# Will this change to a Trainium2 kernel pass its check?

The kernel runs 3 model parts in a row (falcon, hunyuan, whisper) on the 8 cores of one Trainium2 chip. It is written with Tile and Bass and kept as a source tree under src/, which a build step joins into one file. The check builds it, runs it in the instruction-level simulator with the race detector on, and compares the outputs with a reference. The source before the change passes.

## The change

~~~diff
--- a/src/common/layout.py
+++ b/src/common/layout.py
@@ -36,7 +36,7 @@
     wmod345=R0, p=R4, cpt=R4 + 4096, mix2=R4 + 7168, mix2T=R4 + 9984, q2=R4 + 12096, x2b=R4 + 13632, csq=R4 + 15744,
     qc=R5, cT=R5 + 3072, x2rows=R5 + 5184, rall=R5 + 8000, x2tok=R5 + 11072, cAll=R3,
     w_up=R1, part=R1 + 16896, w_down=R0, gate=R0 + 16896, hid=R0 + 22528,
-    t4=R4, o=R4 + 5632, xb=R4 + 7168, u3=R4 + 17856, recv=R2, outg=R2 + 16896,
+    t4=R4, o=R4 + 5632, xb=R4 + 7168, u3=R4 + 17856, recv0=R1 + 25344, outg0=R1 + 28160, recv=R2, outg=R2 + 16896,
 )
 EARLY = [(E1, R2 - 1568), (E2, E3)]
 HUNYUAN_KEPT = [(E3, SHARED[0])]
@@ -47,7 +47,7 @@
     xot=(1, 2), mxt=(3,), acc=(0, 1, 2),
     cacc=(0, 1), cs=(3, 4, 7, 3, 0, 1, 4, 7), css=(2,), ctp=(5,), cpv=(6,), m2t=(2,), coacc=(0, 1, 7),
     mean=(3,), var=(4,), gps=(6, 7, 6), bps=(5,), xps=(6, 7),
-    up=(0, 1, 2, 3, 4, 5), dn=(0, 1, 2, 3, 4, 0, 1, 2, 3, 4, 0, 1, 2, 3, 4, 0, 1, 0),
+    up=(0, 1, 2, 3, 4, 5), dn=(6, 7, 6, 0, 1, 2) + (0, 1) * 6,
 )
 WHISPER = dict(
     mem0=R2, mem1=R2 + 2560, mem2=R2 + 5120,
@@ -55,7 +55,7 @@
 )
 WHISPER_EARLY = [(E1, R2), (E2, E3), (R4 + 9280, R4 + 17856)]
 WHISPER_BESIDE = [(R3, E2), (R1 + 7680, R1 + 16896), (R5, R5 + 11072), (R4 + 17856, R0), (R0 + 31744, R5),
-                  (R1 + 25344, R3), (R0 + 16896, R0 + 22528)]
+                  (R0 + 16896, R0 + 22528), (R2 + 16896, R2 + 19712)]
 WHISPER_BEHIND = [(R1 + 16896, R1 + 25344), (R0 + 26368, R0 + 31744), (R0 + 12800, R0 + 16896), (R4, R4 + 9280),
                   (R2 + 12800, R2 + 16896), (R2 + 19712, R1)]
 WHISPER_KEPT = WHISPER_BESIDE + WHISPER_BEHIND
@@ -90,10 +90,11 @@
     ffn = _of(HUNYUAN, w_up=16896, part=8448, w_down=16896, gate=5632, hid=9216, t4=6336, xb=2112, u3=4608,
               recv=33792, cAll=16896, rall=3072, x2tok=2112)
     _apart("whisper's first weights beside hunyuan's ffn", ffn + HUNYUAN_KEPT + WHISPER_EARLY)
-    down = _of(HUNYUAN, part=8448, w_down=16896, hid=9216, t4=5632, o=2112, recv=33792, x2tok=2112)
+    down = _of(HUNYUAN, part=8448, w_down=16896, hid=9216, t4=5632, o=2112, recv0=5632, recv=16896, x2tok=2112)
+    down.append((R2 + 19712, R2 + 33792))
     down += _of(WHISPER, memT=7680)
     _apart("whisper's first stages beside hunyuan's down projection", down + HUNYUAN_KEPT + WHISPER_EARLY + WHISPER_BESIDE)
     late = _of(WHISPER, memT=7680, w_up=12800, w_down=12800, w_coO=2560, w_coC=1280)
-    outg = (HUNYUAN["outg"], HUNYUAN["outg"] + 2816)
+    outg = (HUNYUAN["outg0"], HUNYUAN["outg0"] + 2816)
     _apart("whisper's x beside its own tiles", late + WHISPER_KEPT + WHISPER_EARLY + [outg])
 
--- a/src/hunyuan/ffn.py
+++ b/src/hunyuan/ffn.py
@@ -63,7 +63,7 @@
             copy(nc, ACT, part[:, cols], d)
             if cols.stop == D:
                 how = dict(rearrange="R p (S n) -> S p R n", sizes={"n": SL})
-                k.exchange.broadcast(k.recv[tt][:], part[:], "down", **how)
+                k.exchange.broadcast(k.recv[tt][:], part[:], "down" if tt else "sent", **how)
         return out
     def tile(self, tt):
         with self.k.nc.named_scope(f"down_tile{tt}"):
@@ -79,7 +79,7 @@
             nc.vector.tensor_tensor(t4[:, 1, :], t4[:, 0, :], k.gsl[:], ALU.mult)
             nc.vector.tensor_tensor(o[:], t4[:, 1, :], k.x2tok[:, tt, :], ALU.add)
             if tt == 0:
-                k.outg[tt].share(k.exchange, o[:], "down")
+                k.outg[tt].share(k.exchange, o[:], "sent")
                 k.outg[tt].store(nc.sync, k.out[block(tt), :])
             else:
                 k.outg[tt].to_rank0(k.exchange, o[:], own=True, group="down")
--- a/src/hunyuan/plan.py
+++ b/src/hunyuan/plan.py
@@ -65,7 +65,9 @@
     k.rall = k.at("rall", [128, 8, OWN], F32)
     k.x2tok = k.at("x2tok", [128, NT, SL], BF)
     k.cAll = [k.at("cAll", [128, 8, KT, HALF], BF, plus=8448 * hf) for hf in range(2)]
-    k.exchange.open(Block([k.m345, *k.cAll, k.rall, k.x2tok], 7))
+    k.recv = [k.at("recv0", [128, 8, SL], BF)]
+    k.outg = [Rows(k.at("outg0", [128, 8, SL], BF))]
+    k.exchange.open(Block([k.m345, *k.cAll, k.rall, k.x2tok, k.recv[0], k.outg[0]], 9))
     k.x2T = k.xpT
     alloc_cross(k)
     q2 = [cq_group(k, 0)]
@@ -106,7 +108,7 @@
     turn_mix2(k, 8, KT)
     warm_pe(k, 1, 4)
     co_part(k, accs, 8, KT)
-def ffn_up(k, meanwhile, load_next):
+def ffn_up(k, down, meanwhile, load_next):
     nc = k.nc
     centre(k)
     meanwhile[0]()
@@ -129,10 +131,16 @@
     own_gate(k)
     load_next()
     up_first(k, {4: lambda: residual_rows(k)})
-    for ht in range(HT):
-        up_second(k, ht)
+    up_second(k, 0)
+    up_second(k, 1)
+    down.tile(0)
+    up_second(k, 2)
+    up_second(k, 3)
+    up_second(k, 4)
+    down.finish(0)
+    up_second(k, 5)
 def down_tiles(k):
-    k.recv = [k.at("recv", [128, 8, SL], BF, plus=2816 * i) for i in range(NT)]
-    k.outg = [Rows(k.at("outg", [128, 8, SL], BF, plus=2816 * i)) for i in range(NT)]
-    return [*k.recv, *k.outg]
+    k.recv += [k.at("recv", [128, 8, SL], BF, plus=2816 * i) for i in range(1, NT)]
+    k.outg += [Rows(k.at("outg", [128, 8, SL], BF, plus=2816 * i)) for i in range(1, NT)]
+    return [*k.recv[1:], *k.outg[1:]]
 
--- a/src/schedule.py
+++ b/src/schedule.py
@@ -24,12 +24,12 @@
     hunyuan.to_x1(h)
     hunyuan.to_x2(h, lambda: load_ahead(w))
     pieces = [lambda: turn_ahead(w, 0), lambda: [turn_ahead(w, f) for f in (1, 2)]]
-    hunyuan.ffn_up(h, pieces, load_next=lambda: load_whisper(w))
+    down = Down(h)
+    hunyuan.ffn_up(h, down, pieces, load_next=lambda: load_whisper(w))
     tiles = [*hunyuan.down_tiles(h), *whisper.receive_tiles(w)]
-    program.exchange.open(Block(tiles, 13 + 20))
+    program.exchange.open(Block(tiles, 11 + 20))
     whisper.take_rows(w, h.outg[0])
     whisper.start(w)
-    down = Down(h)
     whisper.to_x1(w, down)
     whisper.to_cross_mix(w, down)
     whisper.to_output(w)
--- a/src/whisper/plan.py
+++ b/src/whisper/plan.py
@@ -48,75 +48,71 @@
     k.bg = background(k)
     k.bg.units.update(down.units)
     run, warm = k.bg.run, lambda n, bank=4: keep_warm(k, n, bank)
-    down.tile(0)
     down.tile(1)
     k.lnA, out = feature_columns(k, k.rowsA, "lnA", "lnA", F32)
     out()
     qkv_bias(k)
-    down.finish(0)
     load_rest(k)
-    down.tile(2)
-    down.finish(1)
     more_constants(k)
-    down.tile(3)
     ln1_normalize(k)
-    run("D40 D41")
+    run("D20 D21")
     ln1_transpose(k)
-    run("D42")
+    run("D22")
     out = residual_columns(k)
     project_qkv(k, 0)
     project_qkv(k, 1)
     out()
-    down.finish(2)
+    down.finish(1)
     evacuate_qk(k)
     swap_c(k)
     project_qkv(k, 2)
     self_transposes(k)
-    run("k_bias K00")
+    run("D30")
     self_scores(k, 0)
     self_scores(k, 1)
     evacuate_v(k)
-    run("K01 D50")
+    run("D31 D32")
     self_softmax(k, 0)
     self_softmax(k, 1)
     self_mix_transpose(k, (0, 1))
     self_mix(k, (0, 1))
     gather_mixO(k)
-    run("D51 K10")
+    run("D40 D41")
+    down.finish(2)
     self_transposes_c(k)
-    run("D52")
+    run("D42")
     self_scores(k, 2)
-    run("K11 M0")
+    run("D50")
     self_softmax(k, 2)
-    run("K20")
+    run("D51")
     self_mix_transpose(k, (2,))
     self_mix(k, (2,))
     gather_mixC(k)
     row_tables(k)
     late_constants(k)
-    run("K21 T30 T31")
+    run("D52 k_bias K00 K01")
     down.finish(3)
     down.store(1, 2, 3)
-    run("own K30")
+    run("own K10")
     k.res1 = residual(k, k.xb, 4, 0, "res1")
-    o_projection(k, lambda: run("K31"), lambda: run("T40"))
+    o_projection(k, lambda: run("K11"), lambda: run("M0"))
 def to_cross_mix(k, down):
     bg, run, warm = k.bg, k.bg.run, lambda n, bank: keep_warm(k, n, bank)
-    run("norms T41")
+    run("norms K20")
     down.finish(4)
-    run("M2 K40")
+    run("T30 K21")
     fold_cq(k)
     down.finish(5)
     down.store(4, 5)
     bg.loads += late_weights(k)
-    run("K41 T50")
+    run("T31 T40")
     spread_cq(k)
-    run("T51")
+    run("K30 K31 M2 T41")
     swap_k(k, 0, 4)
     down.settle()
-    run("v_bias K50")
+    run("T50 T51")
     cross_q(k)
-    run("K51 M4", load=False)
+    run("K40 K41 K50 K51 M4 v_bias", load=False)
     swap_cq(k)
     cross_q_tiles(k)
     bg.settle()
~~~

## Review

The change moves row tile 0 of the down projection into ffn_up, with new buffers recv0 and outg0 and the group sent. Which offsets lie at R1 + 25344 to R1 + 33792 in the layout file, and which tiles are placed there?

~~~text
$ cat -n src/common/layout.py | sed -n '1,80p'
1	KB = 1024
2	END = 207 * KB + 512
3	SHARED = (209920, END)
4	FALCON = dict(
5	    w_up0=0, w_up1=16 * KB,
6	    x_late=0,
7	    h_in=16 * KB,
8	    w_o=32 * KB,
9	    mix_in=48 * KB,
10	    outbuf=32 * KB,
11	    own=76 * KB,
12	    h2=64 * KB,
13	    x2=80 * KB,
14	    mix_src=88 * KB,
15	    x=92 * KB, xn=100 * KB, h=108 * KB, w_qkv=124 * KB, v=148 * KB, ka=153 * KB, qa=161 * KB, pt=169 * KB,
16	    mix=181 * KB, junk=182 * KB,
17	    w_up2=92 * KB, w_up3=108 * KB, w_down1=124 * KB, w_down2=140 * KB, recv=156 * KB, part=168 * KB,
18	    rest=181 * KB,
19	)
20	FALCON_KEPT = [(189 * KB, SHARED[0])]
21	FALCON_BANKS = dict(acc=(0, 1), s0=(2,), s1=(3,), st=(4,), pv=(6, 7))
22	R4 = 0
23	R0 = R4 + 24640
24	R5 = R0 + 32768
25	E1 = R5 + 13824
26	R2 = E1 + 21440
27	R1 = R2 + 34144
28	R3 = R1 + 30976
29	E2 = R3 + 16896
30	E3 = E2 + 23904
31	HUNYUAN = dict(
32	    wmod01=R2, bm01r=R2 + 11264, wqkv=R2 + 16896, bqkvr=R2 + 28512, cond=R2 + 29568, hrows=R2 + 29920,
33	    bqkv=R2 - 1056, sq=R2 - 1568, ss=R2 - 1184, hT=R2, zn=R2 + 30048, wmod2=R3 + 9856, z=R3 + 5632,
34	    w_o=R1, w_cq=R0, w_co=R2, qT=R4, kT=R4 + 3072, V=R4 + 6144, pt=R4 + 8288, mix=R4 + 22112,
35	    memx=R3, wckv=R5 + 8192,
36	    wmod345=R0, p=R4, cpt=R4 + 4096, mix2=R4 + 7168, mix2T=R4 + 9984, q2=R4 + 12096, x2b=R4 + 13632, csq=R4 + 15744,
37	    qc=R5, cT=R5 + 3072, x2rows=R5 + 5184, rall=R5 + 8000, x2tok=R5 + 11072, cAll=R3,
38	    w_up=R1, part=R1 + 16896, w_down=R0, gate=R0 + 16896, hid=R0 + 22528,
39	    t4=R4, o=R4 + 5632, xb=R4 + 7168, u3=R4 + 17856, recv=R2, outg=R2 + 16896,
40	)
41	EARLY = [(E1, R2 - 1568), (E2, E3)]
42	HUNYUAN_KEPT = [(E3, SHARED[0])]
43	HUNYUAN_BANKS = dict(
44	    condT=(5,), modps=(6, 7, 3), b01ps=(5,), bqkvps=(6,), turnh=(4,), turnv=(0,),
45	    tp=(4, 5, 6, 7),
46	    se=(0, 1, 2, 0, 1, 5), s=(0, 1), st=(2, 4), row=(7,), pv=(6,),
47	    xot=(1, 2), mxt=(3,), acc=(0, 1, 2),
48	    cacc=(0, 1), cs=(3, 4, 7, 3, 0, 1, 4, 7), css=(2,), ctp=(5,), cpv=(6,), m2t=(2,), coacc=(0, 1, 7),
49	    mean=(3,), var=(4,), gps=(6, 7, 6), bps=(5,), xps=(6, 7),
50	    up=(0, 1, 2, 3, 4, 5), dn=(0, 1, 2, 3, 4, 0, 1, 2, 3, 4, 0, 1, 2, 3, 4, 0, 1, 0),
51	)
52	WHISPER = dict(
53	    mem0=R2, mem1=R2 + 2560, mem2=R2 + 5120,
54	    memT=R1, w_up=R0, w_down=R2, w_coO=R0 + 22528, w_coC=R0 + 25088,
55	)
56	WHISPER_EARLY = [(E1, R2), (E2, E3), (R4 + 9280, R4 + 17856)]
57	WHISPER_BESIDE = [(R3, E2), (R1 + 7680, R1 + 16896), (R5, R5 + 11072), (R4 + 17856, R0), (R0 + 31744, R5),
58	                  (R1 + 25344, R3), (R0 + 16896, R0 + 22528)]
59	WHISPER_BEHIND = [(R1 + 16896, R1 + 25344), (R0 + 26368, R0 + 31744), (R0 + 12800, R0 + 16896), (R4, R4 + 9280),
60	                  (R2 + 12800, R2 + 16896), (R2 + 19712, R1)]
61	WHISPER_KEPT = WHISPER_BESIDE + WHISPER_BEHIND
62	WHISPER_BANKS = dict(
63	    lnA=(5,), hT=(7, 5), b_qkv=(2,), xres=(3,), qk=(6,), v=(7,),
64	    qkT=(5,), qkcT=(7,), s=(6, 5, 7), sPT=(6,), smix=(5,),
65	    ahead=(2, 0, 1), memT=(0, 1), kv=(2, 3, 4), kv_late=(6, 7),
66	    x=(5, 6), gram=(7,),
67	    cqrows=(0,), cqgb=(5,), cq=(7,), cqT=(7,), cqcT=(5,),
68	    cs=(0, 3), PT=(0, 3, 1, 4), norm=(0,), co=(2,), coc=(5,),
69	    upgb=(4,), x2t=(7,), up=(0, 1, 2, 3, 4), dn=(7, 5, 0), ln3=(6,), red=(4,),
70	)
71	def _apart(what, spans):
72	    spans = sorted(spans)
73	    for (_, end), (start, _) in zip(spans, spans[1:]):
74	        assert end <= start, (what, end, start)
75	def _of(places, **sizes):
76	    return [(places[key], places[key] + size) for key, size in sizes.items()]
77	def check():
78	    for kept in (FALCON_KEPT, HUNYUAN_KEPT + EARLY, WHISPER_KEPT + WHISPER_EARLY):
79	        _apart("spans of a layer", kept + [SHARED])
80	    down = _of(FALCON, w_up0=32 * KB, outbuf=32 * KB, h2=12 * KB, own=3 * KB, x2=8 * KB, w_down1=32 * KB,
~~~

The layout gives R1 + 25344 up to R3 = R1 + 30976 as a 5632-byte gap behind part (R1 + 16896, 8448 bytes); w_o lies at R1 with an unprinted size. How does the Hunyuan plan order its exchange blocks?

~~~text
$ cat -n src/hunyuan/plan.py | sed -n '1,80p'
1	from src.common.base import ACTF, ALU, BF, F32, block
2	from src.common.evacuate import spread
3	from src.common.exchange import Block
4	from src.common.handover import Rows
5	from src.common.weights import Weight, rows_apart
6	from src.hunyuan.attention import self_attention
7	from src.hunyuan.config import D, E, H, HALF, HID, HT, KT, M_TXT, NT, OWN, SL
8	from src.hunyuan.context import warm_pe
9	from src.hunyuan.cross import (
10	    alloc_cross, co_part, cq_group, cq_norm, cross_scores, cross_turn, cross_values, text_share, turn_mix2,
11	)
12	from src.hunyuan.ffn import alloc_ffn, prepare_up, up_first, up_second
13	from src.hunyuan.mod import mod_finish, mod_matvec, plan_wmod
14	from src.hunyuan.norm2 import centre, deviation, gate_rows, own_gate, residual_rows, split_gate
15	from src.hunyuan.oproj import o_group, residual_base, square, turn_mix
16	from src.hunyuan.qkv import plan_wqkv
17	from src.hunyuan.vectors import plan_early_vectors, turn_vectors
18	def plan_first(k):
19	    k.wm01, plan_m01 = plan_wmod(k, "wmod01", 0, 22 * 128, pieces=2)
20	    vectors = plan_early_vectors(k)
21	    plan = [vectors[0:2], plan_m01[0:1], plan_m01[1:2], plan_m01[2:], vectors[2:], plan_wqkv(k)]
22	    return 3.0, lambda: k.stream.section("hunyuan", plan)
23	def take_rows(k, outbuf, stored):
24	    k.x = [outbuf[t // 2].view(D, 4 * (t % 2), 4) for t in range(NT)]
25	    k.x_stored = stored
26	def open_first(k, outbuf):
27	    k.Kall = k.keep("Kall", [128, 8, 2, M_TXT], BF, "early")
28	    k.Vall = k.keep("Vall", [128, 8, 2, 2, E + 1], BF, "early")
29	    k.mixg = [k.keep(f"mixg{hf}", [HALF, 8, SL], BF, "early") for hf in range(2)]
30	    k.m2, k.m345 = (k.keep(f"mall{n}", [128, 8, n]) for n in (11, 33))
31	    k.exchange.open(Block([k.m2, k.Kall, k.Vall, *k.mixg, outbuf], 7))
32	    text_share(k)
33	def to_self_attention(k):
34	    k.cols = [block(j) for j in range(33)]
35	    part2 = k.keep("part2", [128, 11])
36	    def second():
37	        mod_matvec(k, k.wm2, k.cols[0:KT], part2[:])
38	        k.exchange.broadcast(k.m2[:], part2[:], "sent", repeat="R p t -> S p R t")
39	    self_attention(k, second, lambda: turn_vectors(k))
40	def load_w_co(k, store):
41	    k.stream.after_arrival("w_co", [], k.mixg[1][:])
42	    store()
43	    k.wco = square(k, "w_co", rows_apart)
44	    k.stream.section("w_co", [k.wco.loads()])
45	def to_x1(k):
46	    nc = k.nc
47	    nc.scalar.preload_act_table_set("natural_log_exp_and_others")
48	    k.xpT = k.keep("xpT", [128, KT, OWN])
49	    k.x1T = k.keep("x1T", [128, KT, OWN], F32, "early")
50	    k.x1b = k.keep("x1b", [128, KT, OWN], BF, "early")
51	    k.mixT = k.keep("mixT", [128, KT, OWN], BF, "early")
52	    k.u = k.ring("u", [128, 4, OWN], F32, 2, "early")
53	    mod_finish(k, k.m2[:], k.modT[:, 0:KT], k.vecT[:, 0:KT])
54	    residual_base(k)
55	    turn_mix(k, 0)
56	    turn_mix(k, 1)
57	    for g in range(0, KT, 4):
58	        o_group(k, g)
59	def to_x2(k, load_next):
60	    nc = k.nc
61	    k.rstd = k.keep("rstd", [128, OWN])
62	    k.qc = k.at("qc", [E, H, OWN], BF)
63	    k.cT = k.at("cT", [128, 2, KT, HALF], BF)
64	    k.x2rows = k.at("x2rows", [OWN, D], BF)
65	    k.rall = k.at("rall", [128, 8, OWN], F32)
66	    k.x2tok = k.at("x2tok", [128, NT, SL], BF)
67	    k.cAll = [k.at("cAll", [128, 8, KT, HALF], BF, plus=8448 * hf) for hf in range(2)]
68	    k.exchange.open(Block([k.m345, *k.cAll, k.rall, k.x2tok], 7))
69	    k.x2T = k.xpT
70	    alloc_cross(k)
71	    q2 = [cq_group(k, 0)]
72	    b0 = k.vcol["b_co"]
73	    nc.vector.tensor_tensor(k.x1T[:], k.x1T[:], spread(k.vecT[:, b0:b0 + KT], OWN), ALU.add)
74	    q2.append(cq_group(k, 1))
75	    cq_norm(k, 0, q2[0])
76	    q2.append(cq_group(k, 2))
77	    cq_norm(k, 1, q2[1])
78	    p, pt = [cross_scores(k, 0)], []
79	    q2.append(cq_group(k, 3))
80	    cq_norm(k, 2, q2[2])
~~~

Which tiles, banks and counts does the down projection use, and which steps do tile and finish hold?

~~~text
$ cat -n src/hunyuan/ffn.py | sed -n '1,80p'
1	from src.common.base import ALU, AXX, BF, ENG, F32, block
2	from src.common.evacuate import ACT, copy, gelu, hi_lo
3	from src.common.ordering import scoped
4	from src.common.tensor import accumulate
5	from src.common.topology import arms
6	from src.hunyuan.config import D, HALF, HT, KT, NT, SL
7	def alloc_ffn(k):
8	    k.hid = k.at("hid", [128, HT, NT, 128], BF)
9	    k.u3 = k.ring("u3", [128, 8, HALF], F32, 3)
10	    k.t4 = k.ring("t4", [128, 4, SL], F32, 2)
11	    k.o = k.ring("o", [128, SL], BF, NT)
12	@scoped
13	def prepare_up(k, k0, k1):
14	    nc = k.nc
15	    if k0 == 0:
16	        s3 = k.s3 = k.keep("s3", [128, KT, 2], BF)
17	        hi_lo(nc, s3[:, :, 0], s3[:, :, 1], k.modT[:, KT:2 * KT])
18	        k.bps = k.bank("bps", [128, HT, 2], F32)
19	        k.bup = k.keep("bup", [128, HT])
20	    for kt in range(k0, k1):
21	        w, s, last = k.wup.row(kt), k.s3[:, kt, :], kt == KT - 1
22	        accumulate(nc, [(k.bps[:, ht, :], w[:, block(ht)], s, ht == 0 and kt == 0, last) for ht in range(HT)])
23	        nc.vector.tensor_scalar(k.wup.row(kt), k.wup.row(kt), k.modT[:, 2 * KT + kt:2 * KT + kt + 1], None, ALU.mult)
24	    if k1 == KT:
25	        nc.vector.tensor_reduce(k.bup[:], k.bps[:], AXX, ALU.add)
26	        nc.vector.tensor_tensor(k.bup[:], k.bup[:], k.vecT[:, k.vcol["b_up"]:k.vcol["b_up"] + HT], ALU.add)
27	def up_matmul(k, up, hf, ht, kts=None):
28	    k.wup.stationary(k.nc, up[:], lambda kt: k.cAll[hf][:, :, kt, :], block(ht), kts)
29	def up_finish(k, up, hf, ht):
30	    nc = k.nc
31	    u = k.u3.next()
32	    nc.vector.tensor_tensor(u[:], up[:], k.rall[:, :, HALF * hf:HALF * hf + HALF], ALU.mult)
33	    dst = k.hid[:, ht, 3 * hf:3 * hf + 3, :].rearrange("p i (r j) -> p r i j", r=8)
34	    gelu(nc, dst, u[:].rearrange("p r (i j) -> p r i j", j=16), k.bup[:, ht:ht + 1])
35	@scoped
36	def up_first(k, meanwhile):
37	    ups = [k.bank("up", [128, 8, HALF], F32) for ht in range(HT)]
38	    for kt in range(KT):
39	        for ht in range(HT):
40	            up_matmul(k, ups[ht], 0, ht, [kt])
41	        if kt in meanwhile:
42	            meanwhile[kt]()
43	    for ht in range(HT):
44	        up_finish(k, ups[ht], 0, ht)
45	@scoped
46	def up_second(k, ht):
47	    up = k.bank("up", [128, 8, HALF], F32)
48	    up_matmul(k, up, 1, ht)
49	    up_finish(k, up, 1, ht)
50	class Down:
51	    def __init__(self, k):
52	        self.k, self.parts = k, {}
53	        self.units = {f"D{tt}{c}": (lambda tt=tt, c=c: self.chunk(tt, c)) for tt in range(NT) for c in range(3)}
54	    def chunk(self, tt, c):
55	        k, nc = self.k, self.k.nc
56	        if c == 0:
57	            at = ("part", 2816 * tt) if tt < 3 else ("recv", 2816 * (tt - 3))
58	            self.parts[tt] = k.at(at[0], [128, D], BF, "part", plus=at[1])
59	        part, cols = self.parts[tt], slice(512 * c, min(512 * c + 512, D))
60	        d = k.bank("dn", [128, 512], F32)[:, 0:cols.stop - cols.start]
61	        k.wdn.moving(nc, d, lambda ht: k.hid[:, ht, tt, :], cols)
62	        def out():
63	            copy(nc, ACT, part[:, cols], d)
64	            if cols.stop == D:
65	                how = dict(rearrange="R p (S n) -> S p R n", sizes={"n": SL})
66	                k.exchange.broadcast(k.recv[tt][:], part[:], "down", **how)
67	        return out
68	    def tile(self, tt):
69	        with self.k.nc.named_scope(f"down_tile{tt}"):
70	            for c in range(3):
71	                self.chunk(tt, c)()
72	    def finish(self, tt):
73	        k, nc = self.k, self.k.nc
74	        with nc.named_scope(f"down_finish{tt}"):
75	            r, o, t4 = k.recv[tt], k.o.next(), k.t4.next()
76	            nc.vector.tensor_tensor(t4[:], r[:, 0:4, :], r[:, 4:8, :], ALU.add)
77	            nc.vector.tensor_tensor(t4[:, 0:2, :], t4[:, 0:2, :], t4[:, 2:4, :], ALU.add)
78	            nc.vector.tensor_tensor(t4[:, 0, :], t4[:, 0, :], t4[:, 1, :], ALU.add)
79	            nc.vector.tensor_tensor(t4[:, 1, :], t4[:, 0, :], k.gsl[:], ALU.mult)
80	            nc.vector.tensor_tensor(o[:], t4[:, 1, :], k.x2tok[:, tt, :], ALU.add)
~~~

Plan line 68 opens a block with a count of 7 that becomes 9, and the source uses groups sent and down. What do open, broadcast and the count do in the exchange file?

~~~text
$ cat -n src/common/exchange.py | sed -n '1,80p'
1	from concourse import bass
2	from contextlib import ExitStack
3	from typing import NamedTuple, Sequence
4	from src.common.base import CHIP, NC
5	from src.common.topology import address_of, arms, mask_of, reaching
6	class Block(NamedTuple):
7	    tiles: list
8	    slots: int
9	class Move(NamedTuple):
10	    lanes: Sequence
11	    pieces: list
12	    @staticmethod
13	    def of(lanes, src, to):
14	        return Move(lanes, [(src, to)])
15	def arrivals(plan, rank):
16	    moves = [move for sender in range(NC) for move in plan(sender)]
17	    return sum(len(m.lanes) for m in moves if any(to == rank for _, dsts in m.pieces for to, _ in dsts))
18	class Group:
19	    def __init__(self, slot):
20	        self.slot, self.due, self.sources = slot, dict.fromkeys(range(NC), 0), {r: [] for r in range(NC)}
21	    def sent(self, rank, count, aps):
22	        self.due[rank] += count
23	        self.sources[rank] += aps
24	class Exchange:
25	    def __init__(self, tc, stack):
26	        self.tc, self.nc = tc, tc.nc
27	        self.cc = self.block = None
28	        stack.push(self._leave)
29	    def _leave(self, failed, *_):
30	        if failed is None:
31	            self.close()
32	    def open(self, block):
33	        self.close()
34	        self.block = ExitStack()
35	        opened = self.tc.collective(replica_groups=CHIP, sems=block.slots, shared_outs=[t[:] for t in block.tiles])
36	        self.cc = self.block.enter_context(opened)
37	        self.slots, self.groups = list(self.cc.sems), {}
38	    def close(self):
39	        if self.block is not None:
40	            for name in self.groups:
41	                self.settle(name)
42	            self.block.close()
43	        self.block = None
44	    def slot(self):
45	        return self.slots.pop(0)
46	    def _group(self, name):
47	        if name is None:
48	            return None, {}
49	        if name not in self.groups:
50	            self.groups[name] = Group(self.slot())
51	        return self.groups[name], dict(local_sem=self.groups[name].slot)
52	    def broadcast(self, out, src, group=None, alone=False, **pattern):
53	        slot = self.slot()
54	        group, local = self._group(group)
55	        count = self.cc.remote_dma_broadcast_einops(out, src, remote_sem=slot, **pattern, **local)
56	        for rank in range(NC) if group else ():
57	            group.sent(rank, self.nc.gpsimd.remote_dma_broadcast_local_sem_inc, [src])
58	        self.cc.wait_inc(slot, count, acquire=[out], block_collective=alone)
59	    def send(self, slot, plan, group=None, then=None, engines=()):
60	        group, local = self._group(group)
61	        seen = set()
62	        for arm, rank in arms(self.tc, *engines):
63	            taken, moves, sources = 0, [], []
64	            for lanes, pieces in plan(rank):
65	                mask = mask_of(lanes)
66	                assert not mask & taken, (rank, lanes)
67	                taken |= mask
68	                aimed = []
69	                for src, dsts in pieces:
70	                    to = [(dst, address_of(arm, core, lanes)) for core, dst in dsts]
71	                    aimed.append(([src], [bass.Dst(dst, rid=pa.rid, pnc=pa.pnc, write_sem=slot.sem) for dst, pa in to]))
72	                    sources.append(src)
73	                if len(aimed) == 1:
74	                    moves.append(bass.RemoteDMATransfer(dma_engine_mask=mask, srcs=aimed[0][0], dsts=aimed[0][1]))
75	                else:
76	                    how = dict(pieces=aimed, alu_op=bass.HOSTGEN_ALU_COPY)
77	                    moves.append(bass.RemoteDMATransfer(dma_engine_mask=mask, **how))
78	            if moves:
79	                self.cc.remote_dma_fused(moves, **local)
80	            if rank not in seen and group:
~~~

The first 80 lines of the Hunyuan plan ended inside to_x2. Which broadcasts and which order of steps does the rest hold, and what does ffn_up free or load?

~~~text
$ cat -n src/hunyuan/plan.py | sed -n '80,140p'
80	    cq_norm(k, 2, q2[2])
81	    p.append(cross_scores(k, 1))
82	    pt.append(cross_turn(k, 0, p[0]))
83	    wm345, plan_m345 = plan_wmod(k, "wmod345", 33 * 128, 33 * 128)
84	    k.wup = Weight(k, "w_up", rows_apart(k.ins["w_up"]), KT, HID, 3)
85	    k.stream.after_arrival("wm345", [*plan_m345, *k.wup.loads()], k.Vall[:])
86	    p.append(cross_scores(k, 2))
87	    cross_values(k, 0, pt[0])
88	    cq_norm(k, 3, q2[3])
89	    pt.append(cross_turn(k, 1, p[1]))
90	    p.append(cross_scores(k, 3))
91	    cross_values(k, 1, pt[1])
92	    pt.append(cross_turn(k, 2, p[2]))
93	    warm_pe(k, 2, 2)
94	    turn_mix2(k, 0, 5)
95	    cross_values(k, 2, pt[2])
96	    pt.append(cross_turn(k, 3, p[3]))
97	    accs = [k.bank("coacc", [128, 4, OWN], F32) for _ in range(3)]
98	    co_part(k, accs, 0, 5)
99	    load_next()
100	    cross_values(k, 3, pt[3])
101	    turn_mix2(k, 5, 8)
102	    part345 = k.keep("part345", [128, 33])
103	    mod_matvec(k, wm345, k.cols, part345[:])
104	    k.exchange.broadcast(k.m345[:], part345[:], "sent", repeat="R p t -> S p R t")
105	    co_part(k, accs, 5, 8)
106	    turn_mix2(k, 8, KT)
107	    warm_pe(k, 1, 4)
108	    co_part(k, accs, 8, KT)
109	def ffn_up(k, meanwhile, load_next):
110	    nc = k.nc
111	    centre(k)
112	    meanwhile[0]()
113	    for k0, k1 in ((0, 3), (3, KT)):
114	        k.exchange.broadcast(k.cAll[0][:, :, k0:k1, :], k.cT[:, 0, k0:k1, :], "sent", repeat="R p m t -> S p R m t")
115	    deviation(k)
116	    k.exchange.broadcast(k.rall[:], k.rstd[:], "sent", repeat="R p t -> S p R t")
117	    k.exchange.broadcast(k.cAll[1][:], k.cT[:, 1, :, :], "sent", repeat="R p m t -> S p R m t")
118	    k.wdn = Weight(k, "w_down", rows_apart(k.ins["w_down"]), HT, D, 2)
119	    k.stream.after_arrival("w_down", k.wdn.loads(), k.rall[:])
120	    nc.scalar.preload_act_table(ACTF.Gelu_apprx_tanh)
121	    alloc_ffn(k)
122	    mod_finish(k, k.m345[:, :, 0:2 * KT], k.modT[:, KT:3 * KT], k.vecT[:, KT:3 * KT])
123	    prepare_up(k, 0, KT)
124	    mod_finish(k, k.m345[:, :, 2 * KT:3 * KT], k.modT[:, 3 * KT:4 * KT], k.vecT[:, 3 * KT:4 * KT])
125	    split_gate(k)
126	    meanwhile[1]()
127	    for g in (0, 4, 8):
128	        gate_rows(k, g)
129	    own_gate(k)
130	    load_next()
131	    up_first(k, {4: lambda: residual_rows(k)})
132	    for ht in range(HT):
133	        up_second(k, ht)
134	def down_tiles(k):
135	    k.recv = [k.at("recv", [128, 8, SL], BF, plus=2816 * i) for i in range(NT)]
136	    k.outg = [Rows(k.at("outg", [128, 8, SL], BF, plus=2816 * i)) for i in range(NT)]
137	    return [*k.recv, *k.outg]
~~~

Slots in to_x2's block come to sent 1, m345 1, cAll 3, rall 1, x2tok 1, tile 0 broadcast 1 and share 1, total 9, and the next block's count falls from 13 + 20 to 11 + 20. Open hazards: remote writes into the R1 gap, bank order of dn, part over recv, the whisper heap spans, and stream or Pool order. Which units does background hold?

~~~text
$ cat -n src/whisper/background.py | sed -n '1,80p'
1	from src.common.base import ALU, BF, F32, block
2	from src.common.evacuate import ACT, DVE, copy, shift
3	from src.common.planner import Background
4	from src.whisper.config import HF, NF, NK
5	from src.whisper.frames import AHEAD, alloc_frames, turn_frames
6	from src.whisper.vectors import vector_units
7	def background(k):
8	    clash = lambda pending, name: pending[:1] == "T" and name[0] not in "TD" and pending[1] == name[1]
9	    return Background(k.stream, kv_units(k), clash, lambda: k.last)
10	def kv_units(k):
11	    nc = k.nc
12	    alloc_frames(k)
13	    k.kn = k.keep("kn", [128, 2 * HF], BF)
14	    k.vn = k.keep("vn", [128, NF, 320], BF)
15	    k.b_ckf = k.keep("b_ckf", [128, 3])
16	    k.kv = "kv"
17	    def transpose(f, half):
18	        def unit():
19	            pt = k.bank("memT", [128, 5, 128], BF)
20	            dst = turn_frames(k, f, half, pt)
21	            return lambda: copy(nc, (DVE, ACT)[half], dst, pt[:])
22	        return unit
23	    def k_heads(f, n):
24	        cell = {}
25	        dst, bias = k.kn[:, block(NF * n + f)], k.b_ckf[:, n : n + 1]
26	        cols = slice(192 * n, 192 * n + 128)
27	        def multiply(half):
28	            of_mem = lambda a: k.memT[f][:, a, :]
29	            k.last = k.w_ck.stationary(nc, cell["ps"][:], of_mem, cols, range(5 * half, 5 * half + 5))
30	        def first():
31	            cell["ps"] = k.bank(k.kv, [128, 128], F32)
32	            multiply(0)
33	        def second():
34	            multiply(1)
35	            ps = cell["ps"]
36	            return lambda: shift(nc, (DVE, ACT)[n], dst, ps[:], bias)
37	        def whole():
38	            first()
39	            return second()
40	        return first, second, whole
41	    def k_middle(f):
42	        def unit():
43	            ps = k.bank(k.kv, [128, 128], F32)
44	            for a in range(NK):
45	                for b in range(2):
46	                    nc.tensor.matmul(
47	                        ps[64 * b : 64 * b + 64, :], lhsT=k.w_ck.row(a)[:, 128:192], rhs=k.memT[f + b][:, a, :],
48	                        start=a == 0, stop=a == NK - 1,
49	                    )
50	            def out():
51	                for b in range(2):
52	                    half = slice(64 * b, 64 * b + 64)
53	                    shift(nc, ACT, k.kco[0:64, block(f + b)], ps[half, :], k.b_ckf[half, 2:3])
54	            return out
55	        return unit
56	    def v_block(f):
57	        cell = {}
58	        def first():
59	            cell["ps"] = ps = k.bank(k.kv, [128, 320], F32)
60	            k.last = k.w_cv.moving(nc, ps[:], lambda a: k.memT[f][:, a, :], ts=range(0, 5))
61	        def second():
62	            ps = cell["ps"]
63	            k.last = k.w_cv.moving(nc, ps[:], lambda a: k.memT[f][:, a, :], ts=range(5, NK))
64	            return lambda: nc.vector.tensor_tensor(out=k.vn[:, f, :], in0=ps[:], in1=k.b_cvb[:], op=ALU.add)
65	        return [first, second]
66	    k_bias, norms, own, v_bias = vector_units(k)
67	    units = dict(k_bias=k_bias, norms=norms, own=own, v_bias=v_bias)
68	    for f in range(NF):
69	        v = v_block(f)
70	        for n in range(2):
71	            if f >= AHEAD:
72	                units[f"T{f}{n}"] = transpose(f, n)
73	            for part, unit in zip(("a", "b", ""), k_heads(f, n)):
74	                units[f"K{f}{n}{part}"] = unit
75	            units[f"V{f}{n}"] = v[n]
76	        if f % 2 == 0:
77	            units[f"M{f}"] = k_middle(f)
78	    return units
79	def swap_k(k, lo, hi):
80	    at = block(lo, hi - lo)
~~~

Where does whisper plan start, receive rows and order its units and loads?

~~~text
$ cat -n src/whisper/plan.py | sed -n '1,80p'
1	from src.common.base import BF, F32, NC
2	from src.common.handover import Rows
3	from src.whisper.background import background, swap_k, swap_v
4	from src.whisper.config import CW, D, HF, NF, NK, T, TC
5	from src.whisper.context import core_registers, keep_warm
6	from src.whisper.cross_attn import (
7	    co_projection, cross_mix, cross_norm, cross_out, cross_q, cross_q_tiles, cross_qc_tile, cross_scores,
8	    cross_softmax, cross_spread, cross_transpose, fold_cq, gather_cmix, spread_cq, swap_cq,
9	)
10	from src.whisper.loads import late_weights, load_rest
11	from src.whisper.mlp import exchange_partials, final_residual, fold_up, gather_output, mlp, reduce_columns
12	from src.whisper.project import o_projection, residual, residual_columns
13	from src.whisper.self_attn import (
14	    gather_mixC, gather_mixO, evacuate_qk, evacuate_v, ln1_normalize, ln1_transpose, project_qkv, self_mix,
15	    self_mix_transpose, self_scores, self_softmax, self_transposes, self_transposes_c, swap_c,
16	)
17	from src.whisper.vectors import constants, feature_columns, late_constants, more_constants, qkv_bias, row_tables
18	def take_rows(k, rows):
19	    k.x = rows.view(D, tokens=slice(0, T))
20	def receive_tiles(k):
21	    k.qkc_in = k.keep("qkc_in", [T, 2, 32], BF)
22	    k.cqc = k.keep("cqc", [T, 64], BF)
23	    k.MO = k.keep("MO", [128, NC, T], BF)
24	    k.MC = k.keep("MC", [128, 2, T], BF)
25	    k.X1 = k.keep("X1", [128, NK, T], BF)
26	    k.kx = k.keep("kx", [128, HF], BF)
27	    k.kco = k.keep("kco", [128, HF], BF)
28	    k.kcr = k.keep("kcr", [128, HF], BF)
29	    k.vr = k.keep("vr", [128, NF, 192], BF)
30	    k.vo = k.keep("vo", [128, NF, 128], BF)
31	    k.CO = k.keep("CO", [128, NC, T], BF)
32	    k.CM = k.keep("CM", [64, NC, TC], BF)
33	    k.X2 = k.keep("X2", [128, NK, T], BF)
34	    k.ST1 = k.keep("ST1", [T, NC, 2])
35	    k.ST2 = k.keep("ST2", [T, NC, 2])
36	    k.Y3 = k.keep("Y3", [128, NK * T], BF)
37	    k.OUT = Rows(k.keep("OUT", [T, NC, CW], BF))
38	    shared = [
39	        k.qkc_in, k.cqc, k.MO, k.MC, k.X1, k.kx, k.kcr, k.vr, k.vo, k.CO, k.CM, k.X2, k.ST1, k.ST2, k.Y3, k.OUT,
40	    ]
41	    k.first += [t[:] for t in shared if t is not k.OUT]
42	    return shared
43	def start(k):
44	    k.nc.scalar.preload_act_table_set("natural_log_exp_and_others")
45	    core_registers(k)
46	    constants(k)
47	def to_x1(k, down):
48	    k.bg = background(k)
49	    k.bg.units.update(down.units)
50	    run, warm = k.bg.run, lambda n, bank=4: keep_warm(k, n, bank)
51	    down.tile(0)
52	    down.tile(1)
53	    k.lnA, out = feature_columns(k, k.rowsA, "lnA", "lnA", F32)
54	    out()
55	    qkv_bias(k)
56	    down.finish(0)
57	    load_rest(k)
58	    down.tile(2)
59	    down.finish(1)
60	    more_constants(k)
61	    down.tile(3)
62	    ln1_normalize(k)
63	    run("D40 D41")
64	    ln1_transpose(k)
65	    run("D42")
66	    out = residual_columns(k)
67	    project_qkv(k, 0)
68	    project_qkv(k, 1)
69	    out()
70	    down.finish(2)
71	    evacuate_qk(k)
72	    swap_c(k)
73	    project_qkv(k, 2)
74	    self_transposes(k)
75	    run("k_bias K00")
76	    self_scores(k, 0)
77	    self_scores(k, 1)
78	    evacuate_v(k)
79	    run("K01 D50")
80	    self_softmax(k, 0)
~~~

BESIDE loses R1 + 25344 (5632 bytes) and gains R2 + 16896 (2816 bytes), which may push a kept tile into BEHIND over live Hunyuan tiles. Which tiles does whisper take from its frames, with which shapes?

~~~text
$ grep -rnE '\.keep\(|\.ring\(|\.take\(|\.turns\(|\.at\(|\.ahead\(|keep\b.*=|Weight\(|weight\(' src/whisper
src/whisper/cross_attn.py:13:    full = k.keep("cqrows", [2, CW])
src/whisper/cross_attn.py:15:    k.cq_rows = k.keep("cqrows_hilo", [2, 2, CW], BF)
src/whisper/cross_attn.py:17:    k.row_of = k.keep("row_of", [2, 2, T], BF)
src/whisper/cross_attn.py:25:    k.cq_gb = k.keep("cq_gb", [T, 2, CW])
src/whisper/cross_attn.py:32:    tmp = k.keep("cq_tmp", [T, CW])
src/whisper/cross_attn.py:36:    k.cq = k.keep("cq", [T, CW], BF)
src/whisper/cross_attn.py:66:        k.c_mx, k.c_nm = (k.keep(n, [120, 2]) for n in ("c_mx", "c_nm"))
src/whisper/cross_attn.py:67:        k.c_sum = k.keep("c_sum", [120, 3])
src/whisper/cross_attn.py:68:        k.PT = k.keep("PT", [128, 12, 240], BF)
src/whisper/cross_attn.py:82:    k.P.append(k.keep(f"P{j}", [120, 2 * HF], BF))
src/whisper/cross_attn.py:105:        k.c_rl = k.keep("c_rl", [120, 2])
src/whisper/cross_attn.py:106:        k.c_R = k.keep("c_R", [120, 2, T], BF)
src/whisper/cross_attn.py:107:        k.c_RC = k.keep("c_RC", [120, TC], BF)
src/whisper/cross_attn.py:120:    k.norm = k.keep("norm", [128, T + TC])
src/whisper/cross_attn.py:140:    k.cmixO = k.keep("cmixO", [128, T], BF)
src/whisper/cross_attn.py:141:    k.cmixC = k.keep("cmixC", [64, TC], BF)
src/whisper/mlp.py:16:        k.upGB = k.keep("upGB", [128, NM, 2])
src/whisper/mlp.py:22:    k.res3 = k.keep("res3", [T, CW])
src/whisper/mlp.py:28:    bc = k.keep("ln3_bc", [128, 2, T])
src/whisper/mlp.py:29:    dg = k.keep("ln3_dg", [T, 2, 2, T], BF)
src/whisper/mlp.py:30:    k.hid = k.keep("hid", [128, NM, T], BF)
src/whisper/mlp.py:31:    pre = k.keep("pre", [128, NM, T])
src/whisper/mlp.py:61:    rstd = k.keep("ln3_rstd", [T, 1])[:]
src/whisper/mlp.py:83:    k.y3 = k.keep("y3", [128, NK, T], BF)
src/whisper/mlp.py:104:    k.yc = k.keep("yc", [T, CW], BF)
src/whisper/project.py:11:    k.xb = k.keep("xb", [80, 2, T])
src/whisper/project.py:15:    scaled = k.keep(name + "_g", [80, 2, T])
src/whisper/project.py:22:        final = k.keep(name + "_f", [80, 2, T])
src/whisper/project.py:34:    half = k.keep(name + "h", [80, 2, T], BF)
src/whisper/project.py:48:    raw = k.keep(name + "r", [80, 2, T], BF)
src/whisper/project.py:56:    st = k.keep(name + "_st", [T, 2])
src/whisper/project.py:57:    junk = k.keep(name + "_junk", [T, T])
src/whisper/project.py:65:    full = k.keep(name + "f", [80, 2, T])
src/whisper/project.py:75:    st = k.keep(name + "_tot", [T, 4])
src/whisper/project.py:89:    rstd = k.keep(name + "_rstd", [T, 1])
src/whisper/frames.py:12:    k.mem = {f: k.at(f"mem{f}", [128, D], BF) for f in range(AHEAD)}
src/whisper/frames.py:20:    k.memT[f] = k.keep(f"memT{f}", [128, NK, 128], BF, "early")
src/whisper/frames.py:26:        k.memT[f] = k.at("memT", [128, NK, 128], BF, f"memT{f}", plus=2560 * (f - AHEAD))
src/whisper/plan.py:21:    k.qkc_in = k.keep("qkc_in", [T, 2, 32], BF)
src/whisper/plan.py:22:    k.cqc = k.keep("cqc", [T, 64], BF)
(101 lines in all)
~~~

The whisper plan keeps every unit name in the new order, with K30, K31 and M2 before swap_k(0, 4). How does Background run units, delayed outs and loads?

~~~text
$ cat -n src/common/planner.py | sed -n '80,159p'
80	    def run(self):
81	        waits, users, avail, held = {}, {}, [], {}
82	        for o in self.ops:
83	            pending = [d for d in o.deps if d.end is None]
84	            for d in pending:
85	                users.setdefault(d, []).append(o)
86	            if pending:
87	                waits[o] = len(pending)
88	            else:
89	                avail.append(o)
90	        self.ops = []
91	        while avail:
92	            o, eng, start = self._pick(avail)
93	            avail.remove(o)
94	            for tag in o.opens:
95	                turn = self.turn[tag]
96	                held[o, tag], self.slots[tag][turn] = turn, None
97	                self.turn[tag] = (turn + 1) % len(self.slots[tag])
98	            cost, emit = o.ways[eng]
99	            o.engine, o.end = eng, start + cost
100	            self.clock[eng] = o.end
101	            self.log.append((start, o.end, eng, o.name))
102	            o.last = emit()
103	            if o.pace:
104	                wait_for(self.tc, o.last, o.pace.last, "pacing")
105	            for opener, tag in o.closes:
106	                assert (opener, tag) in held, f"planner: {o.name} closes {opener.name}, which holds no bank"
107	                self.slots[tag][held.pop((opener, tag))] = o.end + SEM_US
108	            for u in users.get(o, ()):
109	                waits[u] -= 1
110	                if not waits[u]:
111	                    del waits[u]
112	                    avail.append(u)
113	        assert not waits, "planner: unreachable ops, such as " + next(iter(waits)).name
114	def in_order(words, jobs):
115	    for word in words.split():
116	        jobs[word[0]](*map(int, word[1:]))
117	class Background:
118	    def __init__(self, stream, units, clash, mark):
119	        self.stream, self.units, self.clash, self.mark = stream, units, clash, mark
120	        self.evacuate, self.pending = None, ""
121	        self.loads = []
122	    def run(self, names, load=True):
123	        for name in names.split():
124	            assert not self.clash(self.pending, name), (self.pending, name)
125	            after = self.units.pop(name)()
126	            self.settle()
127	            self.evacuate, self.pending = after, name
128	            if self.loads and load:
129	                self.stream.behind([self.loads.pop(0)], self.mark())
130	    def settle(self):
131	        if self.evacuate:
132	            self.evacuate()
133	        self.evacuate, self.pending = None, ""
~~~

Background.run pops one load per unit run with load=True once late_weights is queued. Before the change three units (K41, T50, T51) run between late_weights and down.settle(); after it six do (T31, T40, K30, K31, M2, T41), while parts D3 to D5 lie at R2 to R2 + 8448. Which loads does late_weights return, in which order?

~~~text
$ cat -n src/whisper/loads.py | sed -n '38,50p'
38	        setattr(k, name, tile)
39	        loads.append(rows_load(k, tile, inputs))
40	    k.b_qkv = k.ahead("b_qkv", [1, 3 * CW], BF)
41	    return loads + [side_by_side(k, k.b_qkv, ("b_q", "b_k", "b_v"), CW)]
42	def late_weights(k):
43	    k.w_coO = k.at("w_coO", [128, NC, CW], BF)
44	    k.w_coC = k.at("w_coC", [64, 4, CW], BF)
45	    wco = k.ins["w_co"][:, :].rearrange("(i r) c -> r i c", r=320)
46	    k.w_up = weight(k, "w_up", UP, 2, whole=True)
47	    k.w_down = weight(k, "w_down", D, 1, NM, whole=True)
48	    co = [Load(k.w_coO, [(k.w_coO[:, 0::2], wco[0:128])]), Load(k.w_coO, [(k.w_coO[:, 1::2], wco[192:320])])]
49	    co += [Load(k.w_coC, [(k.w_coC[:], wco[128:192])])]
50	    return co + k.w_up.loads() + k.w_down.loads()
~~~

The number of loads per weight depends on how Weight splits its rows. How does Weight chunk rows and which loads does it return?

~~~text
$ grep -rnE . src/common/weights.py
1:from src.common.base import BF, P
2:from src.common.stream import Load
3:from src.common.tensor import chain
4:def rows_apart(src):
5:    return src.rearrange("(t p) c -> p t c", p=P)
6:def rows_along(src, n):
7:    return src.rearrange("(p t) c -> p t c", t=n)
8:class Weight:
9:    def __init__(self, k, key, src, n, cols, per=None, whole=False, plus=0, name=None, frame=None):
10:        self.n, self.cols, self.per = n, cols, per or n
11:        self.src = src if callable(src) else lambda t0, m: src[:, t0 : t0 + m, :]
12:        def place(t0, m):
13:            if key in k.memory.places:
14:                return k.at(key, [P, m, cols], BF, name, plus + 2 * cols * t0)
15:            return k.keep(name or key, [P, m, cols], BF, frame)
16:        one, self.chunks = place(0, n) if whole else None, []
17:        for t0 in range(0, n, self.per):
18:            m = min(self.per, n - t0)
19:            tile = one if whole else place(t0, m)
20:            self.chunks.append((tile, tile[:, t0 : t0 + m, :] if whole else tile[:], t0, m))
21:    def row(self, t):
22:        _, part, t0, _ = self.chunks[t // self.per]
23:        return part[:, t - t0, :]
24:    def load(self, i, queue=None, cols=None):
25:        tile, part, t0, m = self.chunks[i]
26:        if cols is None:
27:            return Load(tile, [(part, self.src(t0, m))], queue)
28:        return Load(tile, [(part[:, :, cols], self.src(t0, m)[:, :, cols])], queue)
29:    def loads(self, split=1):
30:        if split == 1:
31:            return [self.load(i) for i in range(len(self.chunks))]
32:        width = self.cols // split
33:        ranges = [slice(lo, lo + width) for lo in range(0, self.cols, width)]
34:        return [self.load(i, cols=cols) for i in range(len(self.chunks)) for cols in ranges]
35:    def _ends(self, ts, last):
36:        return dict(first=ts[0] == 0, last=ts[-1] == self.n - 1 if last is None else last)
37:    def stationary(self, nc, out, act, cols=slice(None), ts=None, last=None):
38:        ts = ts or range(self.n)
39:        return chain(nc, out, [(self.row(t)[:, cols], act(t)) for t in ts], **self._ends(ts, last))
40:    def moving(self, nc, out, act, cols=slice(None), ts=None, last=None):
(42 lines in all)
~~~

late_weights returns 3 co loads, then 5 w_up and 5 w_down, so six loads before down.settle() stop at the third w_up chunk in R0, short of w_down over the parts at R2. Tile 0 uses banks 6 and 7 in ffn_up behind xps and reads gsl and x2tok: where does norm2 allocate and evacuate those banks and write those tiles?

~~~text
$ cat -n src/hunyuan/norm2.py | sed -n '14,90p'
14	        ts = slice(HALF * hf, HALF * hf + HALF)
15	        total = mean[:, ts].unsqueeze(1).to_broadcast([128, KT, HALF])
16	        nc.vector.scalar_tensor_tensor(k.cT[:, hf, :, :], total, -1.0 / D, k.x2T[:, :, ts], ALU.mult, ALU.add)
17	@scoped
18	def deviation(k):
19	    nc = k.nc
20	    nc.vector.tensor_tensor(k.csq[:], k.cT[:], k.cT[:], ALU.mult)
21	    var = k.bank("var", [128, OWN], F32)
22	    chain(nc, var[:], [(k.ones[:, 0:128], k.csq[:, :, m, :]) for m in range(KT)])
23	    rsqrt_act(nc, k.rstd[:], var[:], 1.0 / D, k.eps)
24	def split_gate(k):
25	    nc = k.nc
26	    k.gate = k.at("gate", [128, D], F32)
27	    k.m5 = k.keep("m5", [128, KT, 2], BF)
28	    hi_lo(nc, k.m5[:, :, 0], k.m5[:, :, 1], k.modT[:, 3 * KT:4 * KT])
29	@scoped
30	def gate_rows(k, g):
31	    nc = k.nc
32	    n = min(4, KT - g)
33	    ps = k.bank("gps", [128, 4, 128], F32)
34	    for i in range(n):
35	        chain(nc, ps[:, i, :], [(k.m5[:, g + i, j:j + 1].to_broadcast([128, 128]), k.ident[:]) for j in range(2)])
36	    copy(nc, ACT, k.gate[:, 128 * g:128 * (g + n)], ps[:, 0:n, :].rearrange("p a b -> p (a b)"))
37	@scoped
38	def own_gate(k):
39	    pid = k.core.on(k.nc.scalar)
40	    k.gsl = k.keep("gsl", [128, SL])
41	    copy(k.nc, ACT, k.gsl[:], k.gate[:, bass.ds(pid * SL, SL)])
42	@scoped
43	def residual_rows(k):
44	    nc = k.nc
45	    gb = k.keep("gb5", [128, KT])
46	    b0 = k.vcol["b_down"]
47	    nc.vector.tensor_tensor(gb[:], k.modT[:, 3 * KT:4 * KT], k.vecT[:, b0:b0 + KT], ALU.mult)
48	    xb = k.at("xb", [128, KT, OWN], BF)
49	    nc.vector.tensor_tensor(xb[:], k.x2T[:], spread(gb[:], OWN), ALU.add)
50	    for m0, m1 in ((0, 6), (6, KT)):
51	        tp = k.bank("xps", [128, 8, 128], BF)
52	        turn(nc, [(tp[0:OWN, m - m0, :], xb[:, m, :]) for m in range(m0, m1)], k.ident)
53	        copy(nc, ACT, k.x2rows[:, 128 * m0:128 * m1], tp[0:OWN, 0:m1 - m0, :].rearrange("p a b -> p (a b)"))
54	    k.exchange.broadcast(k.x2tok[:], k.x2rows[:], "sent", rearrange="R (t j) (S n) -> S (R j) t n", sizes={"j": 16, "n": SL})
~~~

norm2 shows that x2rows and gsl are written before up_second starts, and that banks 6 and 7 are emptied by ACT copies in residual_rows. Does the changed kernel pass the check?

## Verdict

1. Tile 0 of the down projection moves into ffn_up, with recv0 and outg0 in R1 + 25344 to R3 and group sent.
2. Slots: sent, m345, three sends for cAll, one each for x2tok and rall, tile 0 and its share make 9; the next block drops from 13 + 20 to 11 + 20.
3. Remote writes: both tiles are placed before open(), so the collective's start likely orders peers after the w_o reads of to_x1. part ends at R1 + 25344, so it stays apart.
4. Inputs: hid for tile 0 comes from up_first (ffn.py 33), w_down is queued before load_whisper, gsl and x2tok precede tile(0).
5. Parts over recv: D30 takes R2, D40 R2 + 2816 after finish(1), D50 R2 + 5632 after finish(2).
6. Late loads: six units now precede down.settle(), up from three, but the list is 3 co, 5 w_up, 5 w_down, so w_down over the parts at R2 still comes later.
7. Banks: among the background units each dn or memT reuse follows the settle of the earlier unit (planner.py 122-133); the T/K clash assert holds in the new order.
8. Heaviest risk: BESIDE shrinks by 2816 bytes, and a kept tile could spill onto live parts. The tiles seen up to the settle likely fit in BESIDE; some keep lines were not read, so this stays slightly open. It likely holds.

Forecast: passes.

## The check

~~~text
tile_stack_falcon_hunyuan_whisper.py: 52 modules, 3563 lines
Relative error of output 0 in the simulator: 4.741e-03
Relative error of output 1 in the simulator: 5.486e-03
Relative error of output 2 in the simulator: 7.072e-03
1 passed
~~~

## What the pass rests on

The check passed. A candidate guard is the order finish(2) before D50, since D50's part lies on recv[2] at R2 + 5632. What do the docs on Tile say of a tile placed at an offset over one that is still read later?

~~~text
$ grep -rnE 'overlap|released|use after|stale|slot release|waiting for tile slot' docs
(library or docs, not printed)
~~~

Which whole lines surround D50 and finish(2) in the changed whisper plan?

~~~text
$ cat -n src/whisper/plan.py | sed -n '47,122p'
47	def to_x1(k, down):
48	    k.bg = background(k)
49	    k.bg.units.update(down.units)
50	    run, warm = k.bg.run, lambda n, bank=4: keep_warm(k, n, bank)
51	    down.tile(1)
52	    k.lnA, out = feature_columns(k, k.rowsA, "lnA", "lnA", F32)
53	    out()
54	    qkv_bias(k)
55	    load_rest(k)
56	    more_constants(k)
57	    ln1_normalize(k)
58	    run("D20 D21")
59	    ln1_transpose(k)
60	    run("D22")
61	    out = residual_columns(k)
62	    project_qkv(k, 0)
63	    project_qkv(k, 1)
64	    out()
65	    down.finish(1)
66	    evacuate_qk(k)
67	    swap_c(k)
68	    project_qkv(k, 2)
69	    self_transposes(k)
70	    run("D30")
71	    self_scores(k, 0)
72	    self_scores(k, 1)
73	    evacuate_v(k)
74	    run("D31 D32")
75	    self_softmax(k, 0)
76	    self_softmax(k, 1)
77	    self_mix_transpose(k, (0, 1))
78	    self_mix(k, (0, 1))
79	    gather_mixO(k)
80	    run("D40 D41")
81	    down.finish(2)
82	    self_transposes_c(k)
83	    run("D42")
84	    self_scores(k, 2)
85	    run("D50")
86	    self_softmax(k, 2)
87	    run("D51")
88	    self_mix_transpose(k, (2,))
89	    self_mix(k, (2,))
90	    gather_mixC(k)
91	    row_tables(k)
92	    late_constants(k)
93	    run("D52 k_bias K00 K01")
94	    down.finish(3)
95	    down.store(1, 2, 3)
96	    run("own K10")
97	    k.res1 = residual(k, k.xb, 4, 0, "res1")
98	    o_projection(k, lambda: run("K11"), lambda: run("M0"))
99	def to_cross_mix(k, down):
100	    bg, run, warm = k.bg, k.bg.run, lambda n, bank: keep_warm(k, n, bank)
101	    run("norms K20")
102	    down.finish(4)
103	    run("T30 K21")
104	    fold_cq(k)
105	    down.finish(5)
106	    down.store(4, 5)
107	    bg.loads += late_weights(k)
108	    run("T31 T40")
109	    spread_cq(k)
110	    run("K30 K31 M2 T41")
111	    swap_k(k, 0, 4)
112	    down.settle()
113	    run("T50 T51")
114	    cross_q(k)
115	    run("K40 K41 K50 K51 M4 v_bias", load=False)
116	    swap_cq(k)
117	    cross_q_tiles(k)
118	    bg.settle()
119	    swap_k(k, 4, 6)
120	    k.kv = "kv_late"
121	    k.res2 = residual(k, k.x1f, 5, 2, "res2", more=6)
122	    run("V00 V01 V10 V11")
~~~

Line 48 of 02-tile.md deals with tiles placed by hand; the plan prints D50 at line 85, finish(2) at line 81. What does line 48 add on a read of a tile after a later tile was written over it?

~~~text
$ cat -n docs/trainium-docs/programming-models/02-tile.md | sed -n '46,52p'
(library or docs, not printed)
~~~

Line 48 says that a tile placed with offset= gets its first write only once the tiles written before it on its bytes are used for the last time. Does a later finish(2), after the copy of D50 into the part on recv[2], leave the scheduler a cycle between ACT and DVE?

In the changed plan down.finish(2) stands at line 81, before D50 opens its part at recv + 5632, the bytes of recv[2]. This order lets the vector adds of finish(2) be the last use of recv[2] before the ACT copy of D50 writes there. If finish(2) comes after late_constants, the copy, emitted inside run("D51"), must wait for adds which stand behind later steps of the self attention; some of these likely need ACT work behind the copy, so Tile's scheduler should find a cycle at the build.

~~~diff
--- a/src/whisper/plan.py
+++ b/src/whisper/plan.py
@@ -78,7 +78,6 @@
     self_mix(k, (0, 1))
     gather_mixO(k)
     run("D40 D41")
-    down.finish(2)
     self_transposes_c(k)
     run("D42")
     self_scores(k, 2)
@@ -90,6 +89,7 @@
     gather_mixC(k)
     row_tables(k)
     late_constants(k)
+    down.finish(2)
     run("D52 k_bias K00 K01")
     down.finish(3)
     down.store(1, 2, 3)
~~~

A deadlock at the build is likely: the scheduler should report a wait for a tile slot, with the part of D50 waiting for the release of recv[2], whose reader finish(2) stands behind it.

~~~text
tile_stack_falcon_hunyuan_whisper.py: 52 modules, 3563 lines
Relative error of output 0 in the simulator: 4.741e-03
Relative error of output 1 in the simulator: 5.486e-03
Relative error of output 2 in the simulator: 7.072e-03
1 passed
~~~

The delayed finish(2) passed, so that patch left the scheduler no cycle: the wait of the copy was met by adds that could still run. Does finish(2) placed behind finish(5), which needs the part of D50 itself through the tile 5 broadcast, leave a cycle?

The guard tried here is the order of finish(2) before finish(5), because D50 puts tile 5's part on the bytes of recv[2]. With finish(2) behind finish(5), the vector adds of finish(5) wait for recv[5], filled by the broadcast of that part; its first ACT copy waits for the last use of recv[2], which is finish(2), standing behind finish(5) on the vector engine. That is a closed ring. The stores are regrouped so that no store of outg[2] comes before its rows.

~~~diff
--- a/src/whisper/plan.py
+++ b/src/whisper/plan.py
@@ -78,7 +78,6 @@
     self_mix(k, (0, 1))
     gather_mixO(k)
     run("D40 D41")
-    down.finish(2)
     self_transposes_c(k)
     run("D42")
     self_scores(k, 2)
@@ -92,7 +91,7 @@
     late_constants(k)
     run("D52 k_bias K00 K01")
     down.finish(3)
-    down.store(1, 2, 3)
+    down.store(1, 3)
     run("own K10")
     k.res1 = residual(k, k.xb, 4, 0, "res1")
     o_projection(k, lambda: run("K11"), lambda: run("M0"))
@@ -103,7 +102,8 @@
     run("T30 K21")
     fold_cq(k)
     down.finish(5)
-    down.store(4, 5)
+    down.finish(2)
+    down.store(2, 4, 5)
     bg.loads += late_weights(k)
     run("T31 T40")
     spread_cq(k)
~~~

A deadlock is likely: the scheduler should stop at the build, likely naming a tile slot, since the part of tile 5 waits for recv[2], whose last reader stands behind the reader of recv[5].

~~~text
tile_stack_falcon_hunyuan_whisper.py: 52 modules, 3563 lines
E   concourse.bass_interp.DeadlockException: Deadlock detected!
E   Tile part_799_15506 (needed by I-15527, InstTensorCopy from src/common/evacuate.py:4) is waiting for a slot of tag 'offset=98304 bytes=2816 bufs=1 align_bytes=32' of pool 'arena' (bufs=1); all of that tag's slots are held by recv_709_13345.
E   Tile dn_809_15566 (needed by I-15567, InstMatmult from src/common/tensor.py:3) is waiting for a slot of tag 'offset=2048 bytes=2048 bufs=1 align_bytes=32' of pool 'banks' (bufs=1); all of that tag's slots are held by dn_800_15507.
E   If the tiles on a line above must be live at the same time, raise bufs= for their tag or give some of them another tag.
E   If tiles on the same bytes must be live at the same time, give one of them other bytes, for example with offset= or a larger ring window.
Core 0 deadlocked waiting for tile slot part_799_15506 (space=SB, bytes=360448, tag=Some("offset=98304 bytes=2816 bufs=1 align_bytes=32_arena_95")) in I-15527
Core 0 deadlocked waiting for tile slot dn_809_15566 (space=PSUM, bytes=262144, tag=Some("offset=2048 bytes=2048 bufs=1 align_bytes=32_banks_98")) in I-15567
(cores stuck: [0]; every core's waits and its program are in check.log)
1 failed
~~~

## Why

The changed kernel passes, but no run isolates what the moved tile 0, recv0, outg0 or group "sent" rest on. The runs test a neighbouring order in src/whisper/plan.py: D50 puts tile 5's part on the bytes of recv[2], which finish(2) reads. With finish(2) behind finish(5), Tile's scheduler stopped at the build: the part's copy waited for the slot at offset 98304, held by a recv tile. Whether finish(5) alone closes the ring, or an earlier step does, is not isolated.

The first try slipped in supposing a cycle through ACT work behind that copy; with finish(2) after late_constants the check passed.

To carry away: finish(2) held in the tested places ahead of finish(5), before D50 and right after late_constants, and failed directly behind finish(5).

Read before the verdict: src/common/layout.py:1-80, src/hunyuan/plan.py:1-80, src/hunyuan/ffn.py:1-80, src/common/exchange.py:1-80, src/hunyuan/plan.py:80-140, src/whisper/background.py:1-80, src/whisper/plan.py:1-80, src/common/planner.py:80-159, src/whisper/loads.py:38-50, src/hunyuan/norm2.py:14-90.
